# Will this change to a Trainium2 kernel pass its check?

The kernel runs 3 model parts in a row (sdxl, openelm, qwen317) on the 8 cores of one Trainium2 chip. It is written with Tile and Bass and kept as a source tree under src/, which a build step joins into one file. The check builds it, runs it in the instruction-level simulator with the race detector on, and compares the outputs with a reference. The source before the change passes.

## The change

~~~diff
--- a/src/common/order.py
+++ b/src/common/order.py
@@ -14,8 +14,8 @@
                 self.queue.pop(0)
     def drain(self):
         self.take(10**6)
-def warm(k, count, cols=512):
-    ps = k.bank("warm", [P, 512])
+def warm(k, count, cols=512, ps=None):
+    ps = k.bank("warm", [P, 512]) if ps is None else ps
     for _ in range(count):
         k.nc.tensor.matmul(ps[:, 0:cols], k.ident[:], k.zeros[:, 0:cols], start=True, stop=True)
 def after(tc, later, earlier, reason):
--- a/src/qwen317/ffn.py
+++ b/src/qwen317/ffn.py
@@ -9,9 +9,10 @@
     hT, hid, part = k.tile("q_hT_all"), k.tile("q_hid"), k.tile("q_part")
     rhs = lambda n: hT[:, :, 16 * n : 16 * n + 16]
     acts = [k.tile(f"q_act{n}") for n in range(6)]
-    meanwhile()
     reads = [hT, *(k.tile(f"q_w{n}{j}") for n in ("gate", "up") for j in range(6))]
     pipeline.hidden(k, "mm", reads, hid, P, cfg.KT, rhs, lambda i, n, cols: weight(k, i, n, cols), cfg.MTS, ACT.Silu, acts)
+    k.nc.gpsimd.tensor_copy(k.tile("q_mark")[:], hid[:, 5, 0:1])
+    meanwhile()
     down = lambda c, mt: k.tile(f"q_wdown{c // 2}")[:, mt, c % 2 * 512 : c % 2 * 512 + 512]
     pipeline.down(k, "mm", [hid, k.tile("q_wdown0"), k.tile("q_wdown1")], part, [part[:, c, :] for c in range(4)], lambda mt: hid[:, mt, :], down, len(cfg.MTS), 512)
     src = part[:].rearrange("p c n -> p (c n)").rearrange("p (j n) -> p j n", n=cfg.PIECE)
--- a/src/qwen317/plan.py
+++ b/src/qwen317/plan.py
@@ -14,6 +14,7 @@
     region("q_x", [256], BF16, "q_in", "q_out"),
     *[region(f"q_act{n}", [128], BF16, "q_ffn", "q_ffn") for n in range(6)],
     region("q_hid", [6, 128], BF16, "q_ffn", "q_ffn"),
+    region("q_mark", [1], BF16, "q_ffn", "q_ffn"),
     region("q_part", [4, 512], BF16, "q_ffn", "end"),
     region("q_part_all", [8, 256], BF16, "q_in", "q_out"),
     region("q_y", [256], BF16, "q_out", "end"),
--- a/src/sdxl/oproj.py
+++ b/src/sdxl/oproj.py
@@ -9,11 +9,11 @@
 def row_banks(k):
     return [k.bank("row", [P, 320])[:] for _ in range(2)]
 def own_rows_table(k):
-    table = np.zeros((64, 2, P), np.float32)
-    for j, b, i in np.ndindex(2, 2, 32):
-        table[32 * j + i, b, 64 * j + 32 * b + i] = 1
-    table = k.nc.inline_tensor(table.reshape(64, 2 * P), name="s_own_rows_table")
-    k.nc.gpsimd.dma_start(out=k.tile("s_own_rows")[0:64, :, :].rearrange("p b q -> p (b q)"), in_=table[:, :])
+    table = np.zeros((P, 2, 2, P), np.float32)
+    for j, c, b, i in np.ndindex(2, 2, 2, 32):
+        table[32 * (2 * j + c) + i, b, c, 64 * j + 32 * b + i] = 1
+    table = k.nc.inline_tensor(table.reshape(P, 4 * P), name="s_own_rows_table")
+    k.nc.gpsimd.dma_start(out=k.tile("s_own_rows")[:].rearrange("p b c q -> p (b c q)"), in_=table[:, :])
 def begin(k):
     outs, x = row_banks(k), k.tile("s_xown")
     own = lambda n, j: x[0:64, j * cfg.SPLIT : (j + 1) * cfg.SPLIT]
@@ -22,7 +22,7 @@
 def self_out(k, outs):
     nc, got, place, x1 = k.nc, k.tile("s_op_all"), k.tile("s_own_rows"), k.tile("s_x1")
     for c, out in enumerate(outs):
-        chain(nc, out, ((place[0:64, r % 2, :], got[0:64, r, c * 320 : (c + 1) * 320]) for r in range(8)), first=False)
+        chain(nc, out, ((place[:, r % 2, c, :], got[:, r, :]) for r in range(8)), first=False)
     h2, h2T = k.tile("s_h2"), k.tile("s_h2T")
     layer_norm_pair(k, halves(h2), outs, cfg.EPS, "s_ln2", lambda: warm(k, 3), lambda: warm(k, 6))
     for out, ps in zip(halves(x1), outs):
--- a/src/sdxl/plan.py
+++ b/src/sdxl/plan.py
@@ -46,9 +46,9 @@
     region("s_rec", [10], F32, "s_attn", "s_attn"),
     region("s_mix", [2, 320], BF16, "s_attn", "s_attn"),
     region("s_mixT", [2, 3, 128], BF16, "s_attn", "s_attn"),
-    region("s_op", [2, 2, 640], BF16, "s_attn", "s_oproj"),
-    region("s_op_all", [8, 640], BF16, "start", "s_oproj"),
-    region("s_own_rows", [2, 128], BF16, "start", "s_oproj"),
+    region("s_op", [4, 2, 320], BF16, "s_attn", "s_oproj"),
+    region("s_op_all", [8, 320], BF16, "start", "s_oproj"),
+    region("s_own_rows", [2, 2, 128], BF16, "start", "s_oproj"),
     region("s_memT", [16, 128], BF16, "s_attn", "s_ckv"),
     region("s_ckv", [2, 160], BF16, "s_ckv", "s_cq"),
     region("s_ckv_all", [8, 2, 160], BF16, "start", "s_cattn"),
--- a/src/sdxl/selfattn.py
+++ b/src/sdxl/selfattn.py
@@ -9,6 +9,8 @@
 LAST = {2: 0, 4: 1}
 def scores(k, n):
     nc, banks = k.nc, [k.bank("mm", [P, 512]) for _ in range(2)]
+    if n > 1:
+        warm(k, 1, ps=banks[0])
     for half, kv in enumerate(("s_kv", "s_kv_peer")):
         for s, (par, h) in zip(banks, PAIRS[n]):
             m, rows = h // 2, slice(h % 2 * 64, h % 2 * 64 + 64)
@@ -44,7 +46,7 @@
     for c in range(4):
         out = k.bank("mm", [P, 320])
         chain(k.nc, out[:], ((mT[:, kt, :], w[:, kt, c * 320 : (c + 1) * 320]) for kt in range(3)))
-        k.copy("av"[c % 2], op[:, c // 2, par, c % 2 * 320 : c % 2 * 320 + 320], out[:])
+        k.copy("av"[c % 2], op[:, c, par, :], out[:])
 def attend(k):
     ckv.prepare(k)
     vectors.turn(k)
@@ -67,5 +69,5 @@
             partial(k, 0)
     partial(k, 1)
     src = k.tile("s_op")[:].rearrange("p j r c -> p (j r) c")
-    k.exchange.scatter("s_op_all", src, "R (S q) a c -> S (a q) R c", dst=k.tile("s_op_all")[0:64, :, :], hold="sent")
+    k.exchange.scatter("s_op_all", src, "R (S q) a c -> S (a q) R c", hold="sent")
 
~~~

## Review

The diff moves meanwhile() in qwen317/ffn.py, adds a q_mark copy, warms a score bank and reshapes s_op and its scatter. The first question is what src/sdxl/selfattn.py does around the hunks: which banks scores takes, and in what shape and order partial and scatter use s_op.

~~~text
$ cat -n src/sdxl/selfattn.py | sed -n '1,75p'
1	from src.common import vectors
2	from src.common.core import ACT, ALU, BF16, P, X
3	from src.common.linear import chain
4	from src.common.order import warm
5	from src.sdxl import ckv
6	from src.sdxl import config as cfg
7	from src.sdxl.qkv import keys, values
8	PAIRS = [((0, 0), (0, 1)), ((0, 2), (0, 3)), ((0, 4), (1, 4)), ((1, 0), (1, 1)), ((1, 2), (1, 3))]
9	LAST = {2: 0, 4: 1}
10	def scores(k, n):
11	    nc, banks = k.nc, [k.bank("mm", [P, 512]) for _ in range(2)]
12	    for half, kv in enumerate(("s_kv", "s_kv_peer")):
13	        for s, (par, h) in zip(banks, PAIRS[n]):
14	            m, rows = h // 2, slice(h % 2 * 64, h % 2 * 64 + 64)
15	            q = k.tile("s_QT")[rows, m, par:256:2]
16	            nc.tensor.matmul(s[:, half * 256 : half * 256 + 256], q, keys(k.tile(kv))[rows, m, :], start=True, stop=True)
17	    for i, s in enumerate(banks):
18	        u = 2 * n + i
19	        nmax = k.tile("s_nmax")[:, u : u + 1]
20	        nc.vector.tensor_reduce(out=nmax, in_=s[:], axis=X, op=ALU.max, negate=True)
21	        nc.scalar.activation(k.tile(f"s_P{u % 4}")[:], s[:], ACT.Exp, bias=nmax, scale=1.0)
22	def turn(k, u):
23	    p, pT, ps = k.tile(f"s_P{u % 4}"), k.tile(f"s_PT{u % 4}"), k.bank("tr", [P, 4, P], BF16)
24	    for kt in range(4):
25	        k.nc.tensor.transpose(ps[:, kt, :], p[:, kt * P : (kt + 1) * P], k.ident[:])
26	    k.copy("va"[u % 2], pT[:], ps[:])
27	def mix(k, u, outs):
28	    par, h = PAIRS[u // 2][u % 2]
29	    pT = k.tile(f"s_PT{u % 4}")
30	    for kt in range(4):
31	        V = values(k.tile("s_kv" if kt < 2 else "s_kv_peer"))
32	        k.nc.tensor.matmul(outs[par][:, h, :], pT[:, kt, :], V[:, kt % 2, h, :], start=kt == 0, stop=kt == 3)
33	def finish(k, par, outs):
34	    r = k.tile("s_rec")[:, par * 5 : par * 5 + 5]
35	    out = k.tile("s_mix")[:, par, :].rearrange("p (h e) -> p h e", e=64)
36	    k.nc.vector.reciprocal(r, outs[par][:, :, 64])
37	    k.nc.vector.tensor_mul(out, outs[par][:, :, 0:64], r.unsqueeze(2).to_broadcast([P, 5, 64]))
38	def partial(k, par):
39	    mix, mT, op, w = k.tile("s_mix"), k.tile("s_mixT")[:, par], k.tile("s_op"), k.tile("s_wo")
40	    ps = k.bank("tr", [P, 3, P], BF16)
41	    for kt, at in enumerate((0, 128, 192)):
42	        k.nc.tensor.transpose(ps[:, kt, :], mix[:, par, at : at + P], k.ident[:])
43	    k.nc.vector.tensor_copy(mT, ps[:])
44	    for c in range(4):
45	        out = k.bank("mm", [P, 320])
46	        chain(k.nc, out[:], ((mT[:, kt, :], w[:, kt, c * 320 : (c + 1) * 320]) for kt in range(3)))
47	        k.copy("av"[c % 2], op[:, c // 2, par, c % 2 * 320 : c % 2 * 320 + 320], out[:])
48	def attend(k):
49	    ckv.prepare(k)
50	    vectors.turn(k)
51	    for load in k.later:
52	        load()
53	    outs = [k.bank("acc", [P, 5, 65]) for _ in range(2)]
54	    for n in range(len(PAIRS) + 2):
55	        if n < len(PAIRS):
56	            scores(k, n)
57	            warm(k, (5, 3, 1, 0, 0)[n])
58	        if 0 <= n - 1 < len(PAIRS):
59	            turn(k, 2 * n - 2)
60	            turn(k, 2 * n - 1)
61	        if n >= 2:
62	            mix(k, 2 * n - 4, outs)
63	            mix(k, 2 * n - 3, outs)
64	            if n - 2 in LAST:
65	                finish(k, LAST[n - 2], outs)
66	        if n == len(PAIRS):
67	            partial(k, 0)
68	    partial(k, 1)
69	    src = k.tile("s_op")[:].rearrange("p j r c -> p (j r) c")
70	    k.exchange.scatter("s_op_all", src, "R (S q) a c -> S (a q) R c", dst=k.tile("s_op_all")[0:64, :, :], hold="sent")
~~~

The scores function takes two mm banks at line 11 and starts each half at line 16, after which the vector and scalar engines read the bank. s_op holds own rows r and column halves and is scattered at line 70. The question is what take, warm and after in src/common/order.py, a file of the diff, do with banks and queued loads.

~~~text
$ cat -n src/common/order.py | sed -n '1,60p'
1	from concourse import mybir
2	from src.common.core import P
3	class Filler:
4	    def __init__(self):
5	        self.queue = []
6	    def add(self, work):
7	        self.queue.append(work)
8	    def take(self, units):
9	        while units > 0 and self.queue:
10	            try:
11	                next(self.queue[0])
12	                units -= 1
13	            except StopIteration:
14	                self.queue.pop(0)
15	    def drain(self):
16	        self.take(10**6)
17	def warm(k, count, cols=512):
18	    ps = k.bank("warm", [P, 512])
19	    for _ in range(count):
20	        k.nc.tensor.matmul(ps[:, 0:cols], k.ident[:], k.zeros[:, 0:cols], start=True, stop=True)
21	def after(tc, later, earlier, reason):
22	    info = mybir.DependencyInfo(mybir.DependencyClass.Sync, mybir.DependencyReason.DATA)
23	    tc.add_manual_dep(later, earlier.name, info, reason=reason)
~~~

The attend function calls k.exchange.scatter at line 70 of src/sdxl/selfattn.py, whose dst= the diff drops while the pattern stays. The question is where bank is defined, so that the shapes can be followed.

~~~text
$ grep -rnE 'def |meanwhile|q_mark|q_hid|\.scatter\(|s_op_all|s_own_rows|"s_op"|hold=' src/common
src/common/arena.py:8:    def __init__(self, name, shape, dtype, first, last, load=None):
src/common/arena.py:15:    def meets(self, other):
src/common/arena.py:18:def pack(regions, capacity=SBUF_BYTES):
src/common/arena.py:25:def place(regions, capacity):
src/common/arena.py:40:    def __init__(self, sbuf, psum, regions):
src/common/arena.py:43:    def check(self, name):
src/common/arena.py:46:    def tile(self, name):
src/common/arena.py:49:    def set_banks(self, **groups):
src/common/arena.py:51:    def bank(self, group, shape, dtype=mybir.dt.float32):
src/common/core.py:9:    def __init__(self, tc, ins, outs):
src/common/core.py:12:    def tile(self, name):
src/common/core.py:17:    def bank(self, group, shape, dtype=F32):
src/common/core.py:19:    def copy(self, engine, out, in_):
src/common/stream.py:2:def by_block(out, src):
src/common/stream.py:7:    def __init__(self, k, loads, depth=4):
src/common/stream.py:10:    def gate(self, inst):
src/common/stream.py:12:    def start(self, small=3):
src/common/stream.py:24:    def flush(self):
src/common/stream.py:27:    def pump(self, until=None):
src/common/mlp.py:3:def hidden(k, banks, hid, tokens, kts, rhs, weight, mts, act, acts, bias=None):
src/common/mlp.py:20:def down(k, banks, outs, lhs, rhs, mts, cols, engines="av"):
src/common/order.py:4:    def __init__(self):
src/common/order.py:6:    def add(self, work):
src/common/order.py:8:    def take(self, units):
src/common/order.py:15:    def drain(self):
src/common/order.py:17:def warm(k, count, cols=512):
src/common/order.py:21:def after(tc, later, earlier, reason):
src/common/rows.py:3:def halves(ap):
src/common/rows.py:6:def project(k, outs, steps, lhs, w, width, bias=None, more=None, between=None):
src/common/rows.py:19:def turned(k, columns):
src/common/rows.py:24:def tiles(rows, blocks):
src/common/rows.py:26:def strides(rows, blocks):
src/common/rows.py:28:def transposed(k, out, columns):
src/common/rows.py:32:def affine(k, out, ps, gain, bias, tmp):
src/common/rows.py:35:def by_tile(column, blocks, *inner):
src/common/consts.py:4:def same_row(period):
src/common/consts.py:7:def spread():
src/common/consts.py:12:def copy(k, out, in_, engine=None):
src/common/consts.py:14:def early(k, eps):
src/common/consts.py:26:def late(k):
(66 lines in all)
~~~

The results showed that warm issues ident by zeros matmuls into a warm bank. The question is how regions are placed by first and last phase, and how a bank group rotates its tiles.

~~~text
$ cat -n src/common/arena.py | sed -n '1,60p'
1	from concourse import mybir
2	from src.common.stages import ORDER
3	SBUF_BYTES = 191 * 1024
4	BANKS = 8
5	BANK_BYTES = 2048
6	SIZES = {mybir.dt.float32: 4, mybir.dt.bfloat16: 2}
7	class Region:
8	    def __init__(self, name, shape, dtype, first, last, load=None):
9	        self.name, self.shape, self.dtype, self.first, self.last, self.offset = name, shape, dtype, first, last, None
10	        self.load = first if load is None else load
11	        size = SIZES[dtype]
12	        for n in shape[1:]:
13	            size *= n
14	        self.bytes = -(-size // 32) * 32
15	    def meets(self, other):
16	        return self.first <= other.last and other.first <= self.last
17	WEIGHTS = [(1, 1), (1, 0.5), (0.5, 0.5), (2, 1), (1, 2), (0, 1), (1, 0), (0.25, 0.5), (0.5, 1)]
18	def pack(regions, capacity=SBUF_BYTES):
19	    for n, (a, b) in enumerate(WEIGHTS):
20	        try:
21	            return place(sorted(regions, key=lambda r: -(r.bytes**a) * (r.last - r.first + 1) ** b), capacity)
22	        except MemoryError as e:
23	            if n == len(WEIGHTS) - 1:
24	                raise e
25	def place(regions, capacity):
26	    placed = []
27	    for r in regions:
28	        busy = sorted((o.offset, o.offset + o.bytes) for o in placed if o.meets(r))
29	        at = 0
30	        for lo, hi in busy:
31	            if at + r.bytes <= lo:
32	                break
33	            at = max(at, hi)
34	        if at + r.bytes > capacity:
35	            raise MemoryError(f"no room for {r.name} ({r.bytes} bytes, stages {r.first} to {r.last}) at {at}")
36	        r.offset = at
37	        placed.append(r)
38	    return {r.name: r for r in regions}
39	class Arena:
40	    def __init__(self, sbuf, psum, regions):
41	        self.sbuf, self.psum, self.regions, self.now, self.serial = sbuf, psum, pack(regions), 0, 0
42	        self.banks, self.turn = {}, {}
43	    def check(self, name):
44	        r = self.regions[name]
45	        assert r.first <= self.now <= r.last, f"{name} is planned for {ORDER[r.first]} to {ORDER[r.last]}, not {ORDER[self.now]}"
46	    def tile(self, name):
47	        r = self.regions[name]
48	        return self.sbuf.tile(list(r.shape), r.dtype, name=name, offset=r.offset)
49	    def set_banks(self, **groups):
50	        self.banks, self.turn = groups, dict.fromkeys(groups, 0)
51	    def bank(self, group, shape, dtype=mybir.dt.float32):
52	        choice = self.banks[group]
53	        first = choice[self.turn[group] % len(choice)]
54	        self.turn[group] += 1
55	        self.serial += 1
56	        return self.psum.tile(list(shape), dtype, name=f"{group}_{self.serial}", offset=first * BANK_BYTES)
~~~

Regions of non-overlapping stages may share bytes, and each bank call makes a new tile at a rotating bank. Where are scatter, the users of s_op, s_op_all and s_own_rows, and the meanwhile callers?

~~~text
$ grep -rnE 'def scatter|def after|meanwhile|q_mark|q_hid|\.scatter\(|s_op_all|s_own_rows|"s_op"|hold|def meet|set_banks|own_rows_table|oproj\.|"sent"' src
src/sdxl/selfattn.py:39:    mix, mT, op, w = k.tile("s_mix"), k.tile("s_mixT")[:, par], k.tile("s_op"), k.tile("s_wo")
src/sdxl/selfattn.py:69:    src = k.tile("s_op")[:].rearrange("p j r c -> p (j r) c")
src/sdxl/selfattn.py:70:    k.exchange.scatter("s_op_all", src, "R (S q) a c -> S (a q) R c", dst=k.tile("s_op_all")[0:64, :, :], hold="sent")
src/sdxl/ckv.py:18:    k.exchange.gather("s_ckv_all", own[:].rearrange("p t c -> p (t c)"), "R p c -> S p R c", dst=k.tile("s_ckv_all")[:].rearrange("p r t c -> p r (t c)"), hold="sent")
src/sdxl/plan.py:49:    region("s_op", [2, 2, 640], BF16, "s_attn", "s_oproj"),
src/sdxl/plan.py:50:    region("s_op_all", [8, 640], BF16, "start", "s_oproj"),
src/sdxl/plan.py:51:    region("s_own_rows", [2, 128], BF16, "start", "s_oproj"),
src/sdxl/ffn.py:24:        k.exchange.gather(f"s_h3T_all{par}", own[:].rearrange("p k n -> p (k n)"), "R p c -> S p R c", hold="arrived" if par == 1 else None)
src/sdxl/ffn.py:44:    k.exchange.scatter(f"s_part_all{par}", part[:].rearrange("p j h c -> p (j h) c"), "R (S q) a c -> S (a q) R c", hold="arrived" if par == 1 else None)
src/sdxl/oproj.py:11:def own_rows_table(k):
src/sdxl/oproj.py:15:    table = k.nc.inline_tensor(table.reshape(64, 2 * P), name="s_own_rows_table")
src/sdxl/oproj.py:16:    k.nc.gpsimd.dma_start(out=k.tile("s_own_rows")[0:64, :, :].rearrange("p b q -> p (b q)"), in_=table[:, :])
src/sdxl/oproj.py:23:    nc, got, place, x1 = k.nc, k.tile("s_op_all"), k.tile("s_own_rows"), k.tile("s_x1")
src/qwen317/inputs.py:18:    rms_split(k, h[:], y[:], cfg.EPS, cfg.WIDTH, parts, "q_rms", meanwhile=lambda: k.filler.take(1))
src/qwen317/inputs.py:26:    k.exchange.gather("q_hT_all", hT[:].rearrange("p n q -> p (n q)"), "R p c -> S p R c", hold="arrived")
src/qwen317/plan.py:16:    region("q_hid", [6, 128], BF16, "q_ffn", "q_ffn"),
src/qwen317/ffn.py:8:def run(k, meanwhile):
src/qwen317/ffn.py:9:    hT, hid, part = k.tile("q_hT_all"), k.tile("q_hid"), k.tile("q_part")
src/qwen317/ffn.py:12:    meanwhile()
src/qwen317/ffn.py:18:    k.exchange.scatter("q_part_all", src, "R (S q) j c -> S (j q) R c")
src/schedule.py:41:    k.exchange.open(["s_kv_peer", "s_op_all", "s_ckv_all"], held=3)
src/schedule.py:43:    oproj.own_rows_table(k)
src/schedule.py:49:    k.arena.set_banks(tr=(0, 1, 6, 7), warm=(5,))
src/schedule.py:55:    k.arena.set_banks(tr=(0, 1), mm=(2, 3, 4, 5), acc=(6, 7), stat=(7,), row=(2, 3, 4, 5), wide_row=(2, 4), warm=(6,))
src/schedule.py:63:    x1 = oproj.begin(k)
src/schedule.py:68:    oproj.self_out(k, x1)
src/schedule.py:76:    oproj.cross_out(k)
src/schedule.py:80:    k.arena.set_banks(tr=(0, 1), mm=(4, 5, 2, 3), wide=(6,), stat=(7,), warm=(7,))
src/schedule.py:85:    k.arena.set_banks(tr=(0, 1), mm=(2, 3, 6), bg=(4, 5), wide=(6, 3), acc=(7,), stat=(7,), warm=(7,))
src/schedule.py:127:    k.arena.set_banks(tr=(0, 1), mm=(2, 3, 6, 7), bg=(4, 5), wide=(0, 1), warm=(4,))
src/common/arena.py:15:    def meets(self, other):
src/common/arena.py:49:    def set_banks(self, **groups):
src/common/order.py:21:def after(tc, later, earlier, reason):
src/common/exchange.py:21:    def _broadcast(self, name, src, dst, hold=None, **form):
src/common/exchange.py:22:        dst, local = self.k.tile(name)[:] if dst is None else dst, self.local.pop() if hold else None
src/common/exchange.py:24:        self._wait(name, inc, local, self.k.nc.gpsimd.remote_dma_broadcast_local_sem_inc, src, dst, hold)
src/common/exchange.py:25:    def _wait(self, name, inc, local, local_inc, src, dst, hold):
src/common/exchange.py:26:        if hold:
src/common/exchange.py:28:        self.cc.wait_inc(self.sems[name], inc, acquire=[dst], block_collective=hold == "arrived")
src/common/exchange.py:29:    def gather(self, name, src, pattern, dst=None, hold=None):
(54 lines in all)
~~~

The grep showed src/schedule.py opening s_op_all with held=3 at line 41, setting banks at line 55, and the exchange in src/common/exchange.py. Which banks do the mm, row and acc groups share, and in which order do oproj and attend run?

~~~text
$ cat -n src/schedule.py | sed -n '30,100p'
30	    k.arena.now = AT[stage]
31	    k.stream.pump()
32	def resume(k, stage):
33	    k.stream.gate(k.exchange.sent)
34	    at(k, stage)
35	def sdxl(k):
36	    k.pid, k.pool_pid = k.nc.sync.partition_id(), k.nc.gpsimd.partition_id()
37	    load.x_tiles(k)
38	    load.columns(k)
39	    consts.early(k, cfg.EPS)
40	    qkv.prepare(k)
41	    k.exchange.open(["s_kv_peer", "s_op_all", "s_ckv_all"], held=3)
42	    o_load.halves(k)
43	    oproj.own_rows_table(k)
44	    small = vectors.load(k) + load.own_rows(k) + consts.late(k) + q_load.row_weights(k)
45	    k.later = o_load.rope_inputs(k) + o_load.mask_inputs(k) + o_load.gains(k)
46	    k.nc.gpsimd.tensor_copy(k.tile("s_cols32")[:], k.tile("s_cols")[:])
47	    k.stream.pump(until="s_wq")
48	    k.stream.small = small
49	    k.arena.set_banks(tr=(0, 1, 6, 7), warm=(5,))
50	    at(k, "s_ln1")
51	    k.stream.flush()
52	    warm(k, 16)
53	    ln1.run(k)
54	    at(k, "s_qkv")
55	    k.arena.set_banks(tr=(0, 1), mm=(2, 3, 4, 5), acc=(6, 7), stat=(7,), row=(2, 3, 4, 5), wide_row=(2, 4), warm=(6,))
56	    qkv.run(k)
57	    k.arena.now = AT["s_attn"]
58	    load.pad(k)
59	    resume(k, "s_attn")
60	    selfattn.attend(k)
61	    k.arena.now = AT["s_ckv"]
62	    ckv.project(k)
63	    x1 = oproj.begin(k)
64	    o_load.rope(k)
65	    o_load.mask(k)
66	    warm(k, 8)
67	    resume(k, "s_oproj")
68	    oproj.self_out(k, x1)
69	    k.exchange.open(["s_h3T_all1", "s_h3T_all0", "s_part_all1"], held=2)
70	    at(k, "s_cq")
71	    ffn.prepare(k)
72	    crossattn.queries(k)
73	    at(k, "s_cattn")
74	    crossattn.attend(k)
75	    at(k, "s_co")
76	    oproj.cross_out(k)
77	    at(k, "s_ln3")
78	    ffn.norm_and_gather(k)
79	    resume(k, "s_ffn1")
80	    k.arena.set_banks(tr=(0, 1), mm=(4, 5, 2, 3), wide=(6,), stat=(7,), warm=(7,))
81	    y1 = ffn.begin(k, 1, "wide")
82	    warm(k, 12)
83	    ffn.critical(k, 1, "mm")
84	    resume(k, "s_red1")
85	    k.arena.set_banks(tr=(0, 1), mm=(2, 3, 6), bg=(4, 5), wide=(6, 3), acc=(7,), stat=(7,), warm=(7,))
86	    k.filler.add(ffn.background(k, 0, "bg"))
87	    k.filler.take(4)
88	    warm(k, 8)
89	    ffn.reduce(k, 1, y1)
90	def openelm(k):
91	    k.exchange.open(["o_kvT_all", "o_h2T_all"], held=2)
92	    k.arena.now = AT["o_in"]
93	    o_load.pad(k)
94	    k.stream.pump()
95	    k.nc.gpsimd.memset(k.tile("o_V")[:, :, :, 64:65], 1.0)
96	    o_inputs.run(k)
97	    at(k, "o_qkv")
98	    o_qkv.run(k)
99	    at(k, "o_kv")
100	    o_qkv.share_kv(k)
~~~

The scatter of s_op and that of q_part in src/qwen317/ffn.py line 18 both run through src/common/exchange.py. How does scatter split the source by pattern into rows of each core, and which semaphores and local holds order the send and the arrival?

~~~text
$ cat -n src/common/exchange.py | sed -n '1,70p'
1	from concourse import mybir
2	from concourse.replica_groups import get_cc_xor_peer_info
3	from src.common.core import CORES
4	GROUPS = [list(range(CORES))]
5	class Exchange:
6	    def __init__(self, k):
7	        self.k, self.block, self.cc, self.sems = k, None, None, {}
8	    def zero(self, names):
9	        for n in names:
10	            self.k.nc.gpsimd.memset(self.k.tile(n)[:], 0.0)
11	    def open(self, names, held):
12	        self.close()
13	        tiles = [self.k.tile(n) for n in names]
14	        self.block = self.k.tc.collective(replica_groups=GROUPS, shared_outs=[t[:] for t in tiles], sems=len(names) + held)
15	        self.cc = self.block.__enter__()
16	        self.sems, self.local = dict(zip(names, self.cc.sems)), list(self.cc.sems[len(names) :])
17	    def close(self):
18	        if self.block is not None:
19	            self.block.__exit__(None, None, None)
20	            self.block = None
21	    def _broadcast(self, name, src, dst, hold=None, **form):
22	        dst, local = self.k.tile(name)[:] if dst is None else dst, self.local.pop() if hold else None
23	        inc = self.cc.remote_dma_broadcast_einops(dst, src, remote_sem=self.sems[name], local_sem=local, **form)
24	        self._wait(name, inc, local, self.k.nc.gpsimd.remote_dma_broadcast_local_sem_inc, src, dst, hold)
25	    def _wait(self, name, inc, local, local_inc, src, dst, hold):
26	        if hold:
27	            self.sent = self.cc.wait_inc(local, local_inc, acquire_for_writing=[src], block_collective=True)
28	        self.cc.wait_inc(self.sems[name], inc, acquire=[dst], block_collective=hold == "arrived")
29	    def gather(self, name, src, pattern, dst=None, hold=None):
30	        return self._broadcast(name, src, dst, hold, repeat=pattern)
31	    def scatter(self, name, src, pattern, dst=None, hold=None):
32	        return self._broadcast(name, src, dst, hold, rearrange=pattern)
33	    def swap(self, name, src):
34	        dst, sem, local = self.k.tile(name)[:], self.sems[name], self.local.pop()
35	        for arm in self.k.tc.SwitchCoreId([mybir.EngineType.Pool], n=128):
36	            peer = get_cc_xor_peer_info(arm.logical, 1)
37	            engines = bin(peer.peer_dma_mask).count("1")
38	            self.cc.remote_dma(dst, src, remote_sem=sem, local_sem=local, pid=peer.peer_pid, routing_id=peer.peer_routing_id, dma_engine_mask=peer.peer_dma_mask)
39	        self._wait(name, engines, local, engines, src, dst, "arrived")
40	    def to_first(self, name, src):
41	        dst, sem = self.k.tile(name), self.sems[name]
42	        for arm in self.k.tc.SwitchCoreId([mybir.EngineType.Pool], n=128):
43	            rank = arm.logical % CORES
44	            if rank:
45	                peer = get_cc_xor_peer_info(arm.logical, rank)
46	                self.cc.remote_dma(dst[:, rank, :], src, remote_sem=sem, pid=peer.peer_pid, routing_id=peer.peer_routing_id, dma_engine_mask=peer.peer_dma_mask)
47	            else:
48	                peers = [get_cc_xor_peer_info(arm.logical + r, r) for r in range(1, CORES)]
49	                self.k.nc.gpsimd.tensor_copy(dst[:, 0, :], src)
50	                self.cc.wait_inc(sem, sum(bin(p.peer_dma_mask).count("1") for p in peers), acquire=[dst[:]])
~~~

The diff rewrites the selection table and the chain of self_out in src/sdxl/oproj.py. Which rows, halves and widths does the chain add into the row banks in the old form?

~~~text
$ cat -n src/sdxl/oproj.py | sed -n '1,50p'
1	import numpy as np
2	from src.common.core import BF16, P
3	from src.common.linear import chain
4	from src.common.norms import layer_norm_pair
5	from src.common.order import warm
6	from src.common.rows import affine, by_tile, halves, project, tiles, turned
7	from src.common.vectors import column
8	from src.sdxl import config as cfg
9	def row_banks(k):
10	    return [k.bank("row", [P, 320])[:] for _ in range(2)]
11	def own_rows_table(k):
12	    table = np.zeros((64, 2, P), np.float32)
13	    for j, b, i in np.ndindex(2, 2, 32):
14	        table[32 * j + i, b, 64 * j + 32 * b + i] = 1
15	    table = k.nc.inline_tensor(table.reshape(64, 2 * P), name="s_own_rows_table")
16	    k.nc.gpsimd.dma_start(out=k.tile("s_own_rows")[0:64, :, :].rearrange("p b q -> p (b q)"), in_=table[:, :])
17	def begin(k):
18	    outs, x = row_banks(k), k.tile("s_xown")
19	    own = lambda n, j: x[0:64, j * cfg.SPLIT : (j + 1) * cfg.SPLIT]
20	    project(k, outs, [0], lambda n: k.tile("regroup")[0:64, :], own, cfg.SPLIT, bias="sdxl_b_o", more="first")
21	    return outs
22	def self_out(k, outs):
23	    nc, got, place, x1 = k.nc, k.tile("s_op_all"), k.tile("s_own_rows"), k.tile("s_x1")
24	    for c, out in enumerate(outs):
25	        chain(nc, out, ((place[0:64, r % 2, :], got[0:64, r, c * 320 : (c + 1) * 320]) for r in range(8)), first=False)
26	    h2, h2T = k.tile("s_h2"), k.tile("s_h2T")
27	    layer_norm_pair(k, halves(h2), outs, cfg.EPS, "s_ln2", lambda: warm(k, 3), lambda: warm(k, 6))
28	    for out, ps in zip(halves(x1), outs):
29	        nc.scalar.copy(out, ps)
30	    view, tmp = (lambda t: t[:].rearrange("p m (j i) -> p m j i", j=2)), k.tile("s_ln2_t")
31	    gain, bias = (by_tile(column(k, f"sdxl_{n}_c"), 5, 64) for n in "gb")
32	    for lo, hi in ((0, 2), (2, 5)):
33	        ps, part = turned(k, tiles(h2, 5)[lo:hi]), slice(lo, hi)
34	        affine(k, view(h2T)[:, part], view(ps), gain[:, part], bias[:, part], view(tmp)[:, part])
35	def cross_out(k):
36	    mT, outs = k.tile("s_mixcT"), row_banks(k)
37	    weight = lambda n, j: k.tile(f"s_wco{n[0]}")[:, n[1], j * cfg.SPLIT : (j + 1) * cfg.SPLIT]
38	    project(k, outs, ORDER, lambda n: mT[:, n[1], 64 * n[0] : 64 * n[0] + 64], weight, cfg.SPLIT, bias="sdxl_b_co")
39	    for out, ps, x in zip(halves(k.tile("s_x2")), outs, halves(k.tile("s_x1"))):
40	        k.nc.vector.tensor_add(out, ps, x)
41	ORDER = [(j, m) for m in range(5) for j in range(2)]
~~~

The diff places a gpsimd copy of hid into q_mark and moves meanwhile() after the hidden pipeline in src/qwen317/ffn.py. What stands around these lines, and where is the part exchanged after them?

~~~text
$ cat -n src/qwen317/ffn.py | sed -n '1,30p'
1	from src.common import pipeline
2	from src.common.core import ACT, P
3	from src.common.linear import chain
4	from src.qwen317 import config as cfg
5	def weight(k, which, n, cols):
6	    j, m = (n % 4, n // 4) if n < 12 else (4, n - 12) if n < 15 else (5, 0)
7	    return k.tile(f"q_w{('gate', 'up')[which]}{j}")[:, m, cols]
8	def run(k, meanwhile):
9	    hT, hid, part = k.tile("q_hT_all"), k.tile("q_hid"), k.tile("q_part")
10	    rhs = lambda n: hT[:, :, 16 * n : 16 * n + 16]
11	    acts = [k.tile(f"q_act{n}") for n in range(6)]
12	    meanwhile()
13	    reads = [hT, *(k.tile(f"q_w{n}{j}") for n in ("gate", "up") for j in range(6))]
14	    pipeline.hidden(k, "mm", reads, hid, P, cfg.KT, rhs, lambda i, n, cols: weight(k, i, n, cols), cfg.MTS, ACT.Silu, acts)
15	    down = lambda c, mt: k.tile(f"q_wdown{c // 2}")[:, mt, c % 2 * 512 : c % 2 * 512 + 512]
16	    pipeline.down(k, "mm", [hid, k.tile("q_wdown0"), k.tile("q_wdown1")], part, [part[:, c, :] for c in range(4)], lambda mt: hid[:, mt, :], down, len(cfg.MTS), 512)
17	    src = part[:].rearrange("p c n -> p (c n)").rearrange("p (j n) -> p j n", n=cfg.PIECE)
18	    k.exchange.scatter("q_part_all", src, "R (S q) j c -> S (j q) R c")
19	def finish(k):
20	    nc, got, y = k.nc, k.tile("q_part_all"), k.tile("q_y")
21	    ps = k.bank("wide", [P, cfg.PIECE])
22	    chain(nc, ps[:], ((k.ident[:], got[:, r, :]) for r in range(8)))
23	    nc.vector.tensor_add(y[:], ps[:], k.tile("q_x")[:])
24	    k.exchange.to_first("q_y_all", y[:])
25	def store(k):
26	    every, rows = k.tile("q_y_all"), k.outs[2].rearrange("(s q) n -> q s n", s=8)
27	    for j in range(8):
28	        engine = (k.nc.sync, k.nc.scalar, k.nc.gpsimd)[j % 3]
29	        engine.dma_start(out=rows[:, :, j * cfg.PIECE : (j + 1) * cfg.PIECE], in_=every[16 * j : 16 * j + 16, :, :])
~~~

Scatter row 16*(2*c+r)+q equals 32*c+i, as the new table has it, and banks 2 to 5 serve mm. Open hazards: q_mark may read unwritten rows of hid[:, 5], moved meanwhile() may block gpsimd or the collective, and resized regions may repack. What does meanwhile hold, by the end of src/schedule.py?

~~~text
$ cat -n src/schedule.py | sed -n '100,175p'
100	    o_qkv.share_kv(k)
101	    resume(k, "o_attn")
102	    k.exchange.zero(["s_y_all1"])
103	    o_attn.attend(k)
104	    at(k, "o_wo")
105	    o_attn.project(k)
106	    k.filler.drain()
107	    warm(k, 14)
108	    resume(k, "o_ffn0")
109	    k.exchange.open(["o_part_all0", "o_part_all1", "q_hT_all", "s_part_all0", "s_y_all1"], held=2)
110	    ffn.send_out(k, 1)
111	    k.exchange.zero(LAST)
112	    o_ffn.critical(k, 0, "mm")
113	    ffn.send_parts(k, 0)
114	    k.stream.gate(k.exchange.sent)
115	    k.filler.add(o_ffn.background(k, 1, "bg"))
116	    k.filler.take(8)
117	    at(k, "o_red0")
118	    o_ffn.total(k, 0, "wide")
119	    at(k, "q_in")
120	    q_inputs.run(k)
121	    q_inputs.residual(k)
122	    ffn.reduce(k, 0, ffn.begin(k, 0, "wide"))
123	    k.filler.drain()
124	    k.exchange.open(["q_part_all", *LAST], held=0)
125	def qwen(k):
126	    resume(k, "q_ffn")
127	    k.arena.set_banks(tr=(0, 1), mm=(2, 3, 6, 7), bg=(4, 5), wide=(0, 1), warm=(4,))
128	    q_ffn.run(k, lambda: (ffn.send_out(k, 0), k.exchange.to_first("o_y_all0", k.tile("o_y0")[:])))
129	    o_ffn.total(k, 1, "bg")
130	    warm(k, 18)
131	    k.exchange.to_first("o_y_all1", k.tile("o_y1")[:])
132	    for par in (1, 0):
133	        ffn.store(k, par)
134	    o_ffn.store(k, 0)
135	    at(k, "q_out")
136	    q_ffn.finish(k)
137	    q_ffn.store(k)
138	    o_ffn.store(k, 1)
139	def run_all(tc, ins, outs):
140	    k = Core(tc, ins, outs)
141	    with tc.sbuf_pool(name="arena", bufs=1) as sbuf, tc.psum_pool(name="banks", bufs=1) as psum, tc.manual_schedule():
142	        k.arena = Arena(sbuf, psum, REGIONS + o_plan.REGIONS + q_plan.REGIONS)
143	        loads = {**load.weights(k), **o_load.weights(k), **q_load.weights(k)}
144	        k.stream = Stream(k, [(name, loads[name]) for name in LOADS])
145	        k.exchange, k.filler, k.sems = Exchange(k), Filler(), Sems(k)
146	        sdxl(k)
147	        openelm(k)
148	        qwen(k)
149	        k.exchange.close()
~~~

The meanwhile at line 128 of src/schedule.py holds send_out and to_first for o_y_all0, and both now follow the hid read. The hidden and down calls in src/qwen317/ffn.py come from src/common/pipeline.py. Are their writes of hid visible to Tile, or ordered by semaphores of their own that the gpsimd copy does not wait on?

~~~text
$ cat -n src/common/pipeline.py | sed -n '1,80p'
1	from src.common.core import ALU, P
2	from src.common.linear import chain
3	class Sems:
4	    def __init__(self, k):
5	        self.pe, self.act, self.dve = (k.tc.alloc_semaphore(f"pipeline_{n}") for n in ("pe", "act", "dve"))
6	def hidden(k, banks, reads, hid, tokens, kts, rhs, weight, mts, act, acts, bias=None):
7	    nc, sems, n_mt, depth = k.nc, k.sems, len(mts), len(k.arena.banks[banks])
8	    ps = [k.bank(banks, [P, tokens]) for _ in range(depth)]
9	    columns = [k.tile("vectors")] if bias else []
10	    done = {(sems.pe, 2 * n_mt): reads, (sems.act, n_mt): [*acts, *columns, *ps], (sems.dve, n_mt): [hid, *acts, *columns, *ps]}
11	    with k.tc.tile_critical(name="mlp_hidden", done=done):
12	        for i in range(2 * n_mt):
13	            which, mt = divmod(i, n_mt)
14	            bank, cols = ps[i % depth], slice(mts[mt], mts[mt] + P)
15	            if i >= depth:
16	                last = i - depth
17	                nc.tensor.wait_ge(*((sems.act, last + 1) if last < n_mt else (sems.dve, last - n_mt + 1)))
18	            chain(nc, bank[:], ((weight(which, n, cols), rhs(n)) for n in range(kts))).then_inc(sems.pe, 1)
19	            engine = (nc.scalar, nc.vector)[which]
20	            engine.wait_ge(sems.pe, i + 1)
21	            if which == 0:
22	                kw = {} if bias is None else {"bias": bias[0][:, mt : mt + 1]}
23	                nc.scalar.activation(acts[mt][:], bank[:], act, **kw).then_inc(sems.act, 1)
24	                continue
25	            nc.vector.wait_ge(sems.act, mt + 1)
26	            if bias is None:
27	                made = nc.vector.tensor_mul(hid[:, mt, :], bank[:], acts[mt][:])
28	            else:
29	                made = nc.vector.scalar_tensor_tensor(out=hid[:, mt, :], in0=bank[:], scalar=bias[1][:, mt : mt + 1], in1=acts[mt][:], op0=ALU.add, op1=ALU.mult)
30	            made.then_inc(sems.dve, 1)
31	def down(k, banks, reads, part, outs, lhs, rhs, mts, cols):
32	    nc, sems, depth = k.nc, k.sems, len(k.arena.banks[banks])
33	    ps = [k.bank(banks, [P, cols]) for _ in range(depth)]
34	    half = len(outs) // 2
35	    done = {(sems.pe, len(outs)): reads, (sems.act, len(outs) - half): [part, *ps], (sems.dve, half): [part, *ps]}
36	    with k.tc.tile_critical(name="mlp_down", done=done):
37	        for c, out in enumerate(outs):
38	            bank = ps[c % depth]
39	            if c >= depth:
40	                last = c - depth
41	                nc.tensor.wait_ge((sems.act, sems.dve)[last % 2], last // 2 + 1)
42	            chain(nc, bank[:], ((lhs(mt), rhs(c, mt)) for mt in range(mts))).then_inc(sems.pe, 1)
43	            (nc.scalar, nc.vector)[c % 2].wait_ge(sems.pe, c + 1)
44	            copy = (nc.scalar.copy, nc.vector.tensor_copy)[c % 2]
45	            copy(out, bank[:]).then_inc((sems.act, sems.dve)[c % 2], 1)
~~~

Lines 6 to 45 of src/common/pipeline.py count the sems pe, act and dve from one in both hidden and down, and declare hid done at dve 6 if cfg.MTS has six entries. Between the two, q_mark now adds a Pool reader of hid. Does any doc say from where these sems count, and whether sections may share them?

~~~text
$ grep -rnE 'tile_critical|[Cc]ritical (section|block)|done=|sem_clear|(reset|clear)(s|ed)? .*sem' docs
(library or docs, not printed)
~~~

The grep of docs showed in programming-models/02-tile.md, line 147, that values in done= count from the entry of each section and sections may share a semaphore. Open: the region packing, the length of cfg.MTS, and send_out. What does the check of the changed kernel return?

## Verdict

1. The change widens the s_op scatter to 128 rows, warms a score bank, adds a Pool reader of hid and moves meanwhile() behind it. 2. Values: the scatter puts a=(2j+c, r) and q at row 32*(2j+c)+16r+q, which is 32*(2j+c)+i. The new table selects that row for block b and half c and sends it to 64j+32b+i, as the old one did (src/sdxl/oproj.py lines 11 to 25); source, tile and dst agree. 3. Bank: the warm matmul and the score matmuls are on the tensor engine in order, and line 16 of src/sdxl/selfattn.py starts both halves anew before line 20 reads. 4. Shared semaphore: src/common/pipeline.py line 10 lists hid under dve, and down uses dve again. The Tile page says values count from the entry of a section and sections may share a semaphore, so the Pool copy likely gets a cumulative wait that down cannot spoil. This risk weighs most; the library code was not read. 5. Order: the sends in meanwhile() now stand behind the hid copy on Pool, but hidden uses the tensor, scalar and vector engines in its body (lines 12 to 30), so a cycle is unlikely; send_out was not read. 6. Open: packing of the resized regions (src/common/arena.py lines 18 to 37), where s_op_all shrinks per partition from 10240 to 5120 bytes and s_own_rows grows from 512 to 1024, likely fits; hid[:, 5] being written needs six entries in cfg.MTS, likely so. The kernel likely passes.

Forecast: passes.

## The check

~~~text
tile_stack_sdxl_openelm_qwen317.py: 37 modules, 1472 lines
Relative error of output 0 in the simulator: 5.029e-03
Relative error of output 1 in the simulator: 6.229e-03
Relative error of output 2 in the simulator: 7.345e-03
1 passed
~~~

## What the pass rests on

The check passed, with relative errors from 5.029e-03 to 7.345e-03. The order between the section mlp_hidden and the new Pool copy of hid at src/qwen317/ffn.py rests on done= in src/common/pipeline.py line 10. The earlier grep pointed to 02-tile.md lines 140 to 160: may one semaphore stand there with two counts, and what does a count too low leave open?

~~~text
$ cat -n docs/trainium-docs/programming-models/02-tile.md | sed -n '116,178p'
(library or docs, not printed)
~~~

The prints so far did not show the definition of cfg.MTS, whose number of entries sets the dve count in src/common/pipeline.py line 10 at which hid is done and whether hid[:, 5] is the last block written. The hunk of src/qwen317/ffn.py names cfg.MTS. What is its value in src/qwen317?

~~~text
$ grep -rnE 'MTS|q_mark|q_hid' src/qwen317
src/qwen317/config.py:5:MTS = range(0, HID, 128)
src/qwen317/plan.py:16:    region("q_hid", [6, 128], BF16, "q_ffn", "q_ffn"),
src/qwen317/plan.py:17:    region("q_mark", [1], BF16, "q_ffn", "q_ffn"),
src/qwen317/ffn.py:9:    hT, hid, part = k.tile("q_hT_all"), k.tile("q_hid"), k.tile("q_part")
src/qwen317/ffn.py:13:    pipeline.hidden(k, "mm", reads, hid, P, cfg.KT, rhs, lambda i, n, cols: weight(k, i, n, cols), cfg.MTS, ACT.Silu, acts)
src/qwen317/ffn.py:14:    k.nc.gpsimd.tensor_copy(k.tile("q_mark")[:], hid[:, 5, 0:1])
src/qwen317/ffn.py:17:    pipeline.down(k, "mm", [hid, k.tile("q_wdown0"), k.tile("q_wdown1")], part, [part[:, c, :] for c in range(4)], lambda mt: hid[:, mt, :], down, len(cfg.MTS), 512)
~~~

The Tile page showed that a later reader of a listed tile waits for its listed value, that the entry count is added to the body's waits, and that several keys are allowed. MTS is range(0, HID, 128), and q_hid has six blocks. Does the check catch hid released one vector product early, with the acts and banks left at the full count?

The key (sems.dve, n_mt) in src/common/pipeline.py line 10 lets a user of hid after mlp_hidden wait for the last tensor_mul. The new Pool copy in src/qwen317/ffn.py line 14 reads hid[:, 5, 0:1], the block that the last product writes if n_mt is 6. With hid listed at n_mt - 1 the Pool wait is met before that product, and nothing else read orders the two. The kernel should fail with a race between the vector write and the Pool read, or with a like race in another reader of hid.

~~~diff
--- a/src/common/pipeline.py
+++ b/src/common/pipeline.py
@@ -7,7 +7,7 @@
     nc, sems, n_mt, depth = k.nc, k.sems, len(mts), len(k.arena.banks[banks])
     ps = [k.bank(banks, [P, tokens]) for _ in range(depth)]
     columns = [k.tile("vectors")] if bias else []
-    done = {(sems.pe, 2 * n_mt): reads, (sems.act, n_mt): [*acts, *columns, *ps], (sems.dve, n_mt): [hid, *acts, *columns, *ps]}
+    done = {(sems.pe, 2 * n_mt): reads, (sems.act, n_mt): [*acts, *columns, *ps], (sems.dve, n_mt - 1): [hid], (sems.dve, n_mt): [*acts, *columns, *ps]}
     with k.tc.tile_critical(name="mlp_hidden", done=done):
         for i in range(2 * n_mt):
             which, mt = divmod(i, n_mt)
~~~

Data race: the race detector should report a RaceCondition on a hid tile between the last vector product of mlp_hidden and a reader that waits for one count too few, likely the Pool copy into q_mark.

~~~text
tile_stack_sdxl_openelm_qwen317.py: 37 modules, 1472 lines
E   concourse.bass_interp.WorkerRaceCondition: Worker process crashed during simulation: 7 (exit code 1)
E   Worker 7 raised bass_rust.RaceCondition: Single-core race (core 6)
E   READ(q_hid_2731) without proper synchronization with prior op WRITE(q_hid_2731) which is DVE instruction #163, but this READ is only synchronized with DVE instructions through #162.
E   Prior Instruction I-2974 : DVE TensorTensor wait:S[DMAHOSTGEN2_88]>=32 out=[dt.bfloat16@q_hid_2731_set+640:[[768, 128], [1, 128]]] in=[dt.float32@mm_172_2742_set:[[128, 128], [1, 128]], dt.bfloat16@q_act5_2738_set:[[128, 128], [1, 128]]] op=AluOpType.mult  update:S[pipeline_dve]++1 layer=timed_kernel
E   Current Instruction I-2980 :  PL TensorCopy wait:S[DMAHOSTGEN2_88]>=32 out=[dt.bfloat16@q_mark_2979_set:[[1, 128], [1, 1]]] in=[dt.bfloat16@q_hid_2731_set+640:[[768, 128], [1, 1]]]  update:S[Pool_88]++1 layer=timed_kernel
E   Prior WRITE AP: PhysicalAccessPattern(ap=[[768, 128], [1, 128]], offset=640, dtype=dt.bfloat16, dynamic_ap_info=None, memref='q_hid_2731', memsetref='q_hid_2731_set', shape_register=None, bass_ap=None)
E   Current READ AP: PhysicalAccessPattern(ap=[[768, 128], [1, 1]], offset=640, dtype=dt.bfloat16, dynamic_ap_info=None, memref='q_hid_2731', memsetref='q_hid_2731_set', shape_register=None, bass_ap=None)
E   Shadow view of prior WRITE:1960
E   Shadow view of current READ:2000
E   Prior Instruction Traceback:
E     File "test_sim_stack_sdxl_openelm_qwen317.py", line 1161, in test_tile_stack_sdxl_openelm_qwen317
E       _rtest()
E     File "test_sim_stack_sdxl_openelm_qwen317.py", line 867, in test_tile_stack_sdxl_openelm_qwen317
E       _ret = tile_stack_sdxl_openelm_qwen317_kernel(tc, ins, outs)
E     File "src/main.py:8, in tile_stack_sdxl_openelm_qwen317_kernel
E       schedule__run_all(tc, ins, outs)
E     File "src/schedule.py:148, in schedule__run_all
E       schedule__qwen(k)
E     File "src/schedule.py:128, in schedule__qwen
E       qwen317_ffn__run(k, lambda: (sdxl_ffn__send_out(k, 0), k.exchange.to_first("o_y_all0", k.tile("o_y0")[:])))
E     File "src/qwen317/ffn.py:13, in qwen317_ffn__run
E       common_pipeline__hidden(k, "mm", reads, hid, common_core__P, qwen317_config__KT, rhs, lambda i, n, cols: qwen317_ffn__weight(k, i, n, cols), qwen317_config__MTS, common_core__ACT.Silu, acts)
E     File "src/common/pipeline.py:27, in common_pipeline__hidden
E       made = nc.vector.tensor_mul(hid[:, mt, :], bank[:], acts[mt][:])
E   Current Instruction Traceback:
E     File "test_sim_stack_sdxl_openelm_qwen317.py", line 1161, in test_tile_stack_sdxl_openelm_qwen317
E       _rtest()
E     File "test_sim_stack_sdxl_openelm_qwen317.py", line 867, in test_tile_stack_sdxl_openelm_qwen317
E       _ret = tile_stack_sdxl_openelm_qwen317_kernel(tc, ins, outs)
E     File "src/main.py:8, in tile_stack_sdxl_openelm_qwen317_kernel
E       schedule__run_all(tc, ins, outs)
E     File "src/schedule.py:148, in schedule__run_all
E       schedule__qwen(k)
E     File "src/schedule.py:128, in schedule__qwen
E       qwen317_ffn__run(k, lambda: (sdxl_ffn__send_out(k, 0), k.exchange.to_first("o_y_all0", k.tile("o_y0")[:])))
E     File "src/qwen317/ffn.py:14, in qwen317_ffn__run
E       k.nc.gpsimd.tensor_copy(k.tile("q_mark")[:], hid[:, 5, 0:1])
E   caused by RuntimeError: in instruction I-2980: OpDebugInfo(OpDebugInfoData { op_name: None, tensorizer_id: None, filename: Some("tile_stack_sdxl_openelm_qwen317.py"), lineno: Some(896), bass_funcname: Some("qwen317_ffn__run"), kernel_name: Some("test_tile_stack_sdxl_openelm_qwen317:timed_kernel"), 
1 failed
~~~

## Why

The new Pool copy in src/qwen317/ffn.py reads hid[:, 5, 0:1], in the block that the last vector product of mlp_hidden writes. In src/common/pipeline.py line 10, hid is listed at count n_mt of pipeline_dve, and the changed kernel passed. With only hid's entry moved to n_mt - 1, core 6 raised a RaceCondition: the product at offset 640 was DVE instruction #163, while the copy into q_mark was synchronized with DVE only through #162. The runs do not isolate the s_op scatter and its table, the warm matmul in a score bank, the moved meanwhile() or the region packing; the first run shows only that the whole passes. In these runs the kernel held with hid listed at the count of its last product, and the Pool copy raced with hid listed one count lower.

Read before the verdict: src/sdxl/selfattn.py:1-75, src/common/order.py:1-60, src/common/arena.py:1-60, src/schedule.py:30-100, src/common/exchange.py:1-70, src/sdxl/oproj.py:1-50, src/qwen317/ffn.py:1-30, src/schedule.py:100-175, src/common/pipeline.py:1-80.
